# Will this change to a Trainium2 kernel pass its check?

The kernel runs 3 model parts in a row (unet, rnnt, qwen05) on the 8 cores of one Trainium2 chip. It is written with Tile and Bass and kept as a source tree under src/, which a build step joins into one file. The check builds it, runs it in the instruction-level simulator with the race detector on, and compares the outputs with a reference. The source before the change passes.

## The change

~~~diff
--- a/src/qwen05/config.py
+++ b/src/qwen05/config.py
@@ -9,5 +9,6 @@
 HID = 608
 HT = ((0, 128), (128, 128), (256, 128), (384, 128), (512, 96))
 EPS = 1e-6
+FILL = 8
 MASKED = -(2.0**100)
 
--- a/src/qwen05/tables.py
+++ b/src/qwen05/tables.py
@@ -1,5 +1,6 @@
 from concourse import mybir
 from src.common import columns
+from src.common import fill
 from src.common import order
 from src.common.arena import BF16
 from src.qwen05 import config as cf
@@ -19,11 +20,12 @@
         s.pool.up(g.affine_select(out=p.mask[:], in_=p.mask[:], pattern=[[-1, 128]], compare_op=ALU.is_ge, fill=cf.MASKED, base=0, channel_multiplier=1))
         for i in range(2):
             s.pool.up(g.tensor_copy(p.fold[:, i, 16 * i : 16 * i + 16], p.same[:]))
-def loaded(k, p):
+def loaded(k, p, filler):
     nc, v, pairs = k.nc, k.nc.vector, k.arena.pairs
     dve = [p.cols, *p.angles, *p.angles4, p.cos, p.sin, *pairs[2:]]
-    with order.section(k, pe=[p.rows, k.c.ident, *p.angles4, *pairs[2:]], dve=dve) as s:
+    with order.section(k, pe=[p.rows, filler, k.c.ident, *p.angles4, *pairs[1:]], dve=dve) as s:
         s.dve.wait(s.dve, columns.to_columns(k, s, p.cols[:], p.rows[:], 7))
+        fill.emit(k, k.arena.banks(2), filler, cf.FILL)
         for i in (0, 2):
             s.dve.up(v.tensor_scalar_mul(p.cols[:, i : i + 1], p.cols[:, i : i + 1], 0.125))
         for n, (src, wide, out, signs) in enumerate(((p.angles[0], p.angles4[0], p.cos, (1, 1)), (p.angles[1], p.angles4[1], p.sin, (-1, 1)))):
--- a/src/rnnt/config.py
+++ b/src/rnnt/config.py
@@ -9,6 +9,6 @@
 BANKS = ((3, 4, 5), (6, 7, 0))
 UP = 10
 EPS = 1e-5
-FILL = (8, 9)
+FILL = 8
 VECTORS = (("b_in", 20), ("b_mup", 10), ("g_m", 5), ("b_m", 5))
 
--- a/src/rnnt/layer.py
+++ b/src/rnnt/layer.py
@@ -20,9 +20,8 @@
             parts[line] = parts.get(line, []) + tensors
     with order.section(k, **parts) as s:
         project.emit(k, s, p)
-        fill.emit(k, k.arena.banks(6), p.w_in, cf.FILL[0])
+        fill.emit(k, k.arena.banks(6), p.w_in, cf.FILL)
         down.emit(k, s, p, xs, up.emit(k, s, p))
-    fill.run(k, k.arena.pairs[3], p.w_in, cf.FILL[1])
 def send(k, p):
     down.send(k, p)
 
--- a/src/schedule.py
+++ b/src/schedule.py
@@ -30,7 +30,7 @@
             send(rnnt_load.fourth(k, r) + qwen_load.projections(k, w[0], 0) + qwen_load.mixed(k, w[0], 0))
     def in_qwen(i, stage):
         if stage == "start":
-            qwen_tables.loaded(k, q)
+            qwen_tables.loaded(k, q, r.w_in)
         elif i == 0 and stage == "columns":
             rnnt_layer.send(k, r)
         elif i == 0 and stage == "project a":
~~~

## Review

The diff drops a fill just before send in src/rnnt/layer.py, adds one to loaded in src/qwen05/tables.py and passes r.w_in to loaded. Where are fill, the FILL constants and w_in defined and used across src/, and which other places call them?

~~~text
$ grep -rnE 'fill\.(emit|run)|import fill|FILL|w_in\b|def (emit|run)\(' src
src/qwen05/down.py:4:def run(k, h, w, i):
src/qwen05/norm.py:41:def run(k, p, h, gain, sums=None):
src/qwen05/layer.py:11:def run(k, p, weights, sums, during):
src/qwen05/project.py:7:def run(k, p, h, w, turned=False):
src/qwen05/mixed.py:5:def run(k, h, w, then=norm.Nothing()):
src/qwen05/columns.py:7:def emit(k, s, h):
src/qwen05/columns.py:17:def run(k, h):
src/qwen05/fold.py:4:def run(k, p, h, gain=None):
src/qwen05/up.py:7:def run(k, p, h, w, tiles):
src/qwen05/finish.py:1:def run(k, h):
src/qwen05/heads.py:14:def run(k, p, h, other=norm.Nothing()):
src/schedule.py:13:def run(tc, ins, outs):
src/schedule.py:20:            send(unet_load.second(k, u) + rnnt_load.w_in(k, r, 0, 2))
src/schedule.py:25:            send(rnnt_load.w_in(k, r, 2, 5) + unet_load.fourth(k, u) + rnnt_load.first(k, r) + rnnt_load.second(k, r))
src/common/fill.py:3:def emit(k, bank, w, count):
src/common/fill.py:9:def run(k, pair, w, count):
src/common/groupnorm.py:8:def run(k, s, parts, h, outs, t, gain, bias, func, bank, pending=None):
src/common/attend.py:14:def run(k, s, items, p, pt, soft, mask, beside=lambda s, step: None):
src/rnnt/drive.py:6:def run(k, p, x, xrows):
src/rnnt/drive.py:8:    with order.section(k, pe=[p.w_in, x, *pairs[:2]], dve=[p.drive, p.cols, p.xb, xrows, p.bias, *pairs[:2]]) as s:
src/rnnt/drive.py:14:                mm = matmul.accumulate(k, ps[:, m * 64 : m * 64 + 64], ((p.w_in[:, t, at : at + 128], x[:, t, 0 : cf.ROWS]) for t in range(cf.KT)), gate=m0 == m == 0)
src/rnnt/down.py:9:def emit(k, s, p, xs, hid):
src/rnnt/first.py:5:def run(k, p):
src/rnnt/config.py:12:FILL = (8, 9)
src/rnnt/lstm.py:16:def run(k, p):
src/rnnt/layer.py:1:from src.common import fill
src/rnnt/layer.py:18:    for uses in (project.uses(k, p), up.uses(k, p), down.uses(k, p, xs), dict(pe=[p.w_in])):
src/rnnt/layer.py:23:        fill.emit(k, k.arena.banks(6), p.w_in, cf.FILL[0])
src/rnnt/layer.py:25:    fill.run(k, k.arena.pairs[3], p.w_in, cf.FILL[1])
src/rnnt/project.py:9:def emit(k, s, p):
src/rnnt/plan.py:7:        self.w_in, self.w_back = put("r_win", [128, 5, 2560], BF16), put("r_wback", [128, 5, 2560], BF16)
src/rnnt/up.py:9:def emit(k, s, p):
src/rnnt/load.py:6:def w_in(k, p, lo, hi):
src/rnnt/load.py:7:    return [matrix(p.w_in, k.group("rnnt_")["w_in"])[lo:hi]]
src/unet/config.py:9:FILL = (4, 4, 3, 2)
src/unet/layer.py:1:from src.common import fill
src/unet/layer.py:8:def run(k, p, during):
src/unet/layer.py:22:    fill.run(k, pairs[2], p.zeros, cf.FILL[3])
src/unet/project.py:17:def emit(k, s, p):
src/unet/leave.py:7:def run(k, p):
(45 lines in all)
~~~

The grep placed emit and run in src/common/fill.py at lines 3 and 9, w_in in src/rnnt/plan.py line 7, with callers in the rnnt and unet layers. What do emit and run issue, on which engine, and does run hold a section or a wait that emit lacks?

~~~text
$ cat -n src/common/fill.py | sed -n '1,20p'
1	from src.common import order
2	from src.common.arena import F32
3	def emit(k, bank, w, count):
4	    cols = w[:] if len(w.shape) == 2 else w[:].rearrange("p a b -> p (a b)")
5	    ident = k.c.ident32 if w.dtype == F32 else k.c.ident
6	    for _ in range(count):
7	        mm = k.nc.tensor.matmul(bank, lhsT=ident[:], rhs=cols[:, 0:512], start=True, stop=True)
8	    return mm
9	def run(k, pair, w, count):
10	    with order.section(k, pe=[w, k.c.ident32 if w.dtype == F32 else k.c.ident, pair]) as s:
11	        s.pe.up(emit(k, pair[:, 0, :], w, count))
~~~

In src/common/fill.py emit issues only tensor matmuls into the given bank and signals nothing, while run opens a section and raises s.pe on the last matmul. In src/qwen05/tables.py, named by the diff, which tensor and vector instructions stand before and after the inserted emit, and which banks do they use?

~~~text
$ cat -n src/qwen05/tables.py | sed -n '1,60p'
1	from concourse import mybir
2	from src.common import columns
3	from src.common import order
4	from src.common.arena import BF16
5	from src.qwen05 import config as cf
6	ALU = mybir.AluOpType
7	def fixed(k, p):
8	    g = k.nc.gpsimd
9	    with order.section(k, pool=[p.mask, p.perm, p.fold, k.c.ident, k.c.ident32, p.same]) as s:
10	        s.pool.up(g.memset(p.mask[:], 0.0))
11	        for b in range(4):
12	            s.pool.up(g.tensor_copy(p.perm[:, b * 32 : b * 32 + 32], k.c.ident[:, (b ^ 1) * 32 : (b ^ 1) * 32 + 32]))
13	        s.pool.up(g.memset(p.fold[:], 0.0))
14	        s.pool.up(g.tensor_copy(p.same[:], k.c.ident32[:, 0:16]))
15	        s.pool.own()
16	        for r in range(1, 8):
17	            s.pool.up(g.tensor_tensor(out=p.same[:], in0=p.same[:], in1=k.c.ident32[:, 16 * r : 16 * r + 16], op=ALU.add))
18	            s.pool.own()
19	        s.pool.up(g.affine_select(out=p.mask[:], in_=p.mask[:], pattern=[[-1, 128]], compare_op=ALU.is_ge, fill=cf.MASKED, base=0, channel_multiplier=1))
20	        for i in range(2):
21	            s.pool.up(g.tensor_copy(p.fold[:, i, 16 * i : 16 * i + 16], p.same[:]))
22	def loaded(k, p):
23	    nc, v, pairs = k.nc, k.nc.vector, k.arena.pairs
24	    dve = [p.cols, *p.angles, *p.angles4, p.cos, p.sin, *pairs[2:]]
25	    with order.section(k, pe=[p.rows, k.c.ident, *p.angles4, *pairs[2:]], dve=dve) as s:
26	        s.dve.wait(s.dve, columns.to_columns(k, s, p.cols[:], p.rows[:], 7))
27	        for i in (0, 2):
28	            s.dve.up(v.tensor_scalar_mul(p.cols[:, i : i + 1], p.cols[:, i : i + 1], 0.125))
29	        for n, (src, wide, out, signs) in enumerate(((p.angles[0], p.angles4[0], p.cos, (1, 1)), (p.angles[1], p.angles4[1], p.sin, (-1, 1)))):
30	            for b in range(4):
31	                count = s.dve.up(v.tensor_scalar_mul(wide[:, :, b, :], src[:], float(signs[b % 2])))
32	            s.pe.wait(s.dve, count)
33	            ps = k.arena.banks(5 + n).bitcast(BF16)
34	            for i in range(4):
35	                mm = nc.tensor.transpose(ps[:, i * 128 : i * 128 + 128], wide[:, i, :, :].rearrange("p b c -> p (b c)"), k.c.ident[:])
36	            s.dve.wait(s.pe, s.pe.up(mm))
37	            s.dve.up(v.tensor_copy(out[:], ps[:, 0:512]))
~~~

The diff names k.arena.banks(2) and pairs[1:]; where are banks, pairs and the section helper defined, and which other lines use banks?

~~~text
$ grep -rnE 'def (banks|section|to_columns|accumulate)|pairs =|\.banks\b|banks\(|class .*(Section|Line|Arena)' src
src/qwen05/norm.py:35:def section(k, other, pe, act, dve):
src/qwen05/tables.py:23:    nc, v, pairs = k.nc, k.nc.vector, k.arena.pairs
src/qwen05/tables.py:33:            ps = k.arena.banks(5 + n).bitcast(BF16)
src/qwen05/up.py:9:    pairs = [k.arena.pairs[(tiles.start + m) % 4] for m in range(len(hts))]
src/qwen05/heads.py:15:    pairs = k.arena.pairs
src/common/arena.py:30:class Arena:
src/common/arena.py:35:        self.pairs = [self.nc.alloc_psum_tensor(f"banks{i}", [128, 2, BANK], F32) for i in range(4)]
src/common/arena.py:36:    def banks(self, n):
src/common/order.py:2:class Line:
src/common/order.py:14:class Lines:
src/common/order.py:23:def section(k, **uses):
src/common/columns.py:2:def to_columns(k, s, cols, rows, bank):
src/common/columns.py:4:    ps = k.arena.banks(bank)
src/common/matmul.py:1:def accumulate(k, out, terms, start=True, stop=True, gate=False):
src/common/groupnorm.py:13:    ps = k.arena.banks(bank)
src/common/attend.py:15:    nc, pairs, banks = k.nc, k.arena.pairs, k.arena.banks
src/common/attend.py:40:            it, ps, rows = items[n], banks(4 + n % 2).bitcast(BF16), items[n].q.shape[1]
src/common/attend.py:43:            turned[n] = s.pe.up(turn.blocks(k, banks(4 + n % 2), [p[n % 2][0:rows, r * 128 : r * 128 + 128] for r in range(tiles)], rows))
src/common/attend.py:52:            ps, w = banks(6 + n % 2)[0:rows, 0:64], soft[0:rows, n, :]
src/rnnt/drive.py:7:    v, pairs = k.nc.vector, k.arena.pairs
src/rnnt/drive.py:11:            ps, n = k.arena.banks(b), m1 - m0
src/rnnt/first.py:6:    nc, pairs, banks = k.nc, k.arena.pairs, k.arena.banks
src/rnnt/first.py:10:            s.dve.wait(s.pe, s.pe.up(turn.blocks(k, banks(bank), [rows[:, m * 128 : m * 128 + 128] for m in range(cf.KT)], cf.SEQ)))
src/rnnt/first.py:11:            s.dve.up(nc.vector.tensor_copy(out[:], turn.view(banks(bank), 128, cf.KT * cf.SEQ)))
src/rnnt/lstm.py:9:            k.arena.banks(bank)[:, 0 : (m1 - m0) * 16], lhsT=k.c.ident32[:], rhs=p.drive[:, i, m0:m1, :].rearrange("p m s -> p (m s)"), start=True, stop=False)
src/rnnt/lstm.py:11:    ps = k.arena.banks(bank)
src/rnnt/lstm.py:17:    nc, v, a, pairs = k.nc, k.nc.vector, k.nc.scalar, k.arena.pairs
src/rnnt/lstm.py:30:            infor, cand, outg = (k.arena.banks(b) for b in banks)
src/rnnt/layer.py:23:        fill.emit(k, k.arena.banks(6), p.w_in, cf.FILL[0])
src/rnnt/up.py:7:    pairs = k.arena.pairs[1:]
src/rnnt/up.py:10:    nc, v, banks, n = k.nc, k.nc.vector, k.arena.banks, cf.ROWS
src/rnnt/up.py:13:    s.dve.wait(s.pe, s.pe.up(turn.blocks(k, banks(2), tiles, n)))
src/rnnt/up.py:14:    ps = turn.view(banks(2), 128, cf.KT * n)
src/rnnt/up.py:21:        ps, bias = banks(4 + m % 4)[:, m // 4 * n : m // 4 * n + n], p.col["b_mup"][:, m : m + 1]
src/unet/layer.py:9:    pairs = k.arena.pairs
src/unet/project.py:40:        ps = k.arena.banks(4 + b)
src/unet/project.py:47:    ps = k.arena.banks(7)[:, 0 : cf.MINE]
src/unet/leave.py:8:    nc, banks, pairs = k.nc, k.arena.banks, k.arena.pairs
src/unet/leave.py:12:        s.dve.wait(s.pe, s.pe.up(turn.blocks(k, banks(0), [*pairs_of_heads, p.last[:]], n)))
src/unet/leave.py:13:        s.pe.wait(s.dve, s.dve.up(nc.vector.tensor_copy(p.mixt[:].rearrange("p r t -> p (r t)"), turn.view(banks(0), 128, 5 * n))))
(48 lines in all)
~~~

The diff puts emit on bank 2 after the to_columns call, line 26 of the source before the change, and before the scalings, with no s.pe.up for the fill; the grep placed section in src/common/order.py line 23. How does the section credit a tensor for the engines listed?

~~~text
$ cat -n src/common/order.py | sed -n '1,60p'
1	from contextlib import contextmanager
2	class Line:
3	    def __init__(self, tc, engine, name):
4	        self.engine, self.sem, self.n = engine, tc.alloc_semaphore(name), 0
5	    def up(self, inst):
6	        inst.then_inc(self.sem, 1)
7	        self.n += 1
8	        return self.n
9	    def wait(self, other, n):
10	        if n > 0:
11	            self.engine.wait_ge(other.sem, n)
12	    def own(self):
13	        self.wait(self, self.n)
14	class Lines:
15	    def __init__(self, tc):
16	        nc = tc.nc
17	        self.pe, self.act, self.dve = Line(tc, nc.tensor, "pe"), Line(tc, nc.scalar, "act"), Line(tc, nc.vector, "dve")
18	        self.pool = Line(tc, nc.gpsimd, "pool")
19	        self.early = []
20	    def finished(self, line, n, *tensors):
21	        self.early.append((line, n, tensors))
22	@contextmanager
23	def section(k, **uses):
24	    done, lines = {}, k.lines
25	    lines.early = []
26	    for name in uses:
27	        getattr(lines, name).n = 0
28	    with k.tc.tile_critical(done=done):
29	        yield lines
30	        for line, n, tensors in [(getattr(lines, e), getattr(lines, e).n, t) for e, t in uses.items()] + lines.early:
31	            done.setdefault((line.sem, n), []).extend(t[:] for t in tensors)
~~~

Bank 2 and r_win must be placed: the earlier grep gave pairs and banks in src/common/arena.py lines 35 and 36. How does the arena put tensors in SBUF, and which may share bytes with another?

~~~text
$ cat -n src/common/arena.py | sed -n '1,60p'
1	from concourse import mybir
2	F32, BF16 = mybir.dt.float32, mybir.dt.bfloat16
3	BYTES = {F32: 4, BF16: 2}
4	BANK = 512
5	KB = 1024
6	SIZE = 207 * KB + 512
7	REGIONS = {
8	    "consts": (0, 1.75),
9	    "tables": (1.75, 12.5),
10	    "unet weights": (12.5, 27.5),
11	    "rnnt rows": (12.5, 15.25),
12	    "qwen first": (15.25, 22.5),
13	    "rnnt weights": (27.5, 109),
14	    "unet gathers": (54, 62),
15	    "unet convs": (62, 68.5),
16	    "qwen weights 1": (27.5, 70.5),
17	    "qwen half 0": (70.75, 97.75),
18	    "qwen shared": (97.75, 109),
19	    "qwen half 1": (109, 141.5),
20	    "unet work": (109, 145.5),
21	    "rnnt work": (109, 141.5),
22	    "rnnt vectors": (145.5, 151.5),
23	    "rnnt slots": (141.5, 151.75),
24	    "unet slots": (151.75, 161.75),
25	    "qwen weights 0": (162, 205),
26	    "zeros": (162, 164),
27	    "angles": (205, 207.5),
28	    "qwen slots": (162, 190),
29	}
30	class Arena:
31	    def __init__(self, tc):
32	        self.nc = tc.nc
33	        self.slab = self.nc.alloc_sbuf_tensor("arena", [128, SIZE], mybir.dt.uint8)
34	        self.base = self.nc.sbuf_base - SIZE
35	        self.pairs = [self.nc.alloc_psum_tensor(f"banks{i}", [128, 2, BANK], F32) for i in range(4)]
36	    def banks(self, n):
37	        return self.pairs[n // 2][:, n % 2, :]
38	    def region(self, name):
39	        return Region(self, *(int(kb * KB) for kb in REGIONS[name]))
40	class Region:
41	    def __init__(self, arena, at, end):
42	        self.arena, self.at, self.end = arena, at, end
43	    def __call__(self, name, shape, dtype):
44	        size = BYTES[dtype]
45	        for n in shape[1:]:
46	            size *= n
47	        at, self.at = self.at, self.at + -(-size // 32) * 32
48	        assert at % 32 == 0 and self.at <= self.end, (name, self.at / KB, self.end / KB)
49	        return self.arena.nc.alloc_sbuf_tensor_at(name, list(shape), dtype, offset=self.arena.base + at)
~~~

The diff passes r.w_in into qwen_tables.loaded at stage start of in_qwen. In src/schedule.py, when is that stage reached relative to the w_in loads that the first grep showed at lines 20 and 25, and what loads are sent before it that could overlay w_in?

~~~text
$ cat -n src/schedule.py | sed -n '1,70p'
1	from src.common.kernel import Kernel
2	from src.qwen05 import layer as qwen_layer
3	from src.qwen05 import load as qwen_load
4	from src.qwen05 import plan as qwen_plan
5	from src.qwen05 import tables as qwen_tables
6	from src.rnnt import layer as rnnt_layer
7	from src.rnnt import load as rnnt_load
8	from src.rnnt import plan as rnnt_plan
9	from src.unet import layer as unet_layer
10	from src.unet import load as unet_load
11	from src.unet import plan as unet_plan
12	MOVES = 49
13	def run(tc, ins, outs):
14	    k = Kernel(tc, ins, outs)
15	    u, r, q = unet_plan.Plan(k), rnnt_plan.Plan(k), qwen_plan.Plan(k)
16	    w = [qwen_plan.Weights(k, i) for i in range(2)]
17	    send = k.stream.send
18	    def in_unet(stage):
19	        if stage == "conv1":
20	            send(unet_load.second(k, u) + rnnt_load.w_in(k, r, 0, 2))
21	            qwen_tables.fixed(k, q)
22	        elif stage == "conv2":
23	            send(unet_load.third(k, u))
24	        elif stage == "heads":
25	            send(rnnt_load.w_in(k, r, 2, 5) + unet_load.fourth(k, u) + rnnt_load.first(k, r) + rnnt_load.second(k, r))
26	    def in_rnnt(stage):
27	        if stage == "drive":
28	            send(rnnt_load.third(k, r) + qwen_load.vectors(k, q))
29	        elif stage == "steps":
30	            send(rnnt_load.fourth(k, r) + qwen_load.projections(k, w[0], 0) + qwen_load.mixed(k, w[0], 0))
31	    def in_qwen(i, stage):
32	        if stage == "start":
33	            qwen_tables.loaded(k, q)
34	        elif i == 0 and stage == "columns":
35	            rnnt_layer.send(k, r)
36	        elif i == 0 and stage == "project a":
37	            send(qwen_load.up(k, w[0], 0) + qwen_load.down(k, w[0], 0))
38	        elif i == 0 and stage == "up a":
39	            k.store(1, r.slots, range(4))
40	            send(qwen_load.projections(k, w[1], 1) + qwen_load.mixed(k, w[1], 1))
41	        elif i == 0 and stage == "down a":
42	            send(qwen_load.up(k, w[1], 1) + qwen_load.down(k, w[1], 1))
43	    with tc.manual_schedule(), k.x.open(u.shared + r.shared + q.shared, MOVES):
44	        send(unet_load.first(k, u))
45	        k.table("Silu")
46	        unet_layer.run(k, u, in_unet)
47	        k.table("Sigmoid")
48	        rnnt_layer.steps(k, r, u.y, u.yrows, in_rnnt)
49	        k.table("Exp")
50	        k.store(0, u.slots, range(6))
51	        rnnt_layer.mlp(k, r, q.halves)
52	        qwen_layer.run(k, q, w, r.sums, in_qwen)
53	        for h in q.halves:
54	            k.store(2, h.slots, h.tiles)
~~~

src/common/order.py lines 30 and 31 credit each engine's listed tensors at its last count, and src/common/arena.py overlaps rnnt weights with qwen weights 1, half 0 and shared. Hazards: w_in overwritten before tables, bank 2 shared, uncredited matmuls. Where exactly does src/rnnt/plan.py place w_in?

~~~text
$ cat -n src/rnnt/plan.py | sed -n '1,50p'
1	from src.common.arena import BF16, F32
2	from src.rnnt.config import VECTORS
3	COUNT = sum(n for _, n in VECTORS)
4	class Plan:
5	    def __init__(self, k):
6	        put = k.arena.region("rnnt weights")
7	        self.w_in, self.w_back = put("r_win", [128, 5, 2560], BF16), put("r_wback", [128, 5, 2560], BF16)
8	        self.w_o = put("r_wo", [128, 5, 640], BF16)
9	        self.w_up, self.w_down = put("r_wup", [128, 5, 1280], BF16), put("r_wdown", [128, 10, 640], BF16)
10	        put = k.arena.region("rnnt vectors")
11	        self.rows, self.cols = put("r_rows", [COUNT, 128], BF16), put("r_cols", [128, COUNT], F32)
12	        self.bias = put("r_bias", [64, 2, 640], BF16)
13	        self.hc = [put("r_h0", [16, 640], BF16), put("r_c0", [16, 640], BF16)]
14	        put = k.arena.region("rnnt rows")
15	        self.yrows, self.yout = put("r_yrows", [64, 640], BF16), put("r_yout", [64, 640], BF16)
16	        put = k.arena.region("rnnt work")
17	        self.state0, self.cell = put("r_state0", [128, 80], BF16), put("r_cell", [128, 80], F32)
18	        self.drive = put("r_drive", [128, 4, 20, 16], F32)
19	        self.sig, self.sigo = put("r_sig", [128, 160], F32), put("r_sigo", [128, 80], F32)
20	        self.cand, self.out = put("r_cand", [128, 80], F32), put("r_out", [128, 80], F32)
21	        self.fc, self.ig = put("r_fc", [128, 80], F32), put("r_ig", [128, 80], F32)
22	        self.trail = put("r_trail", [128, 5, 64], BF16)
23	        self.xb, self.x1 = put("r_xb", [64, 2, 320], F32), put("r_x1", [64, 2, 320], F32)
24	        self.stats, self.mv, self.w = put("r_stats", [64, 2, 6], F32), put("r_mv", [64, 2], F32), put("r_w", [64, 4], F32)
25	        self.sums = put("r_sums", [64, 2], F32)
26	        self.hn, self.h = put("r_hn", [64, 640], BF16), put("r_h", [128, 5, 64], BF16)
27	        self.hid = put("r_hid", [128, 10, 64], BF16)
28	        self.slots = k.arena.region("rnnt slots")("r_slots", [64, 8, 640], BF16)
29	        self.shared = [self.slots]
30	        at, self.col = 0, {}
31	        for name, n in VECTORS:
32	            self.col[name] = self.cols[:, at : at + n]
33	            at += n
~~~

src/schedule.py line 33 runs the tables at stage start of qwen_layer.run, while line 40 sends layer 1 weights later, at stage up a. In src/qwen05/layer.py, which sections come before and after stage start, and does the start stage occur for both halves or layers?

~~~text
$ cat -n src/qwen05/layer.py | sed -n '1,50p'
1	from src.qwen05 import columns
2	from src.qwen05 import down
3	from src.qwen05 import finish
4	from src.qwen05 import fold
5	from src.qwen05 import heads
6	from src.qwen05 import mixed
7	from src.qwen05 import norm
8	from src.qwen05 import project
9	from src.qwen05 import up
10	FIRST, LAST = slice(0, 3), slice(3, 5)
11	def run(k, p, weights, sums, during):
12	    a, b = p.halves
13	    for h in (a, b):
14	        norm.run(k, p, h, 0, sums)
15	    during(0, "start")
16	    for i, w in enumerate(weights):
17	        if i == 0:
18	            columns.run(k, a)
19	            during(i, "columns")
20	        project.run(k, p, a, w, turned=True)
21	        during(i, "project a")
22	        if i:
23	            fold.run(k, p, b, 2 * i)
24	        heads.run(k, p, a)
25	        project.run(k, p, b, w)
26	        mixed.run(k, a, w)
27	        heads.run(k, p, b, norm.Beside(k, p, a, 2 * i + 1))
28	        k.table("Silu")
29	        up.run(k, p, a, w, FIRST)
30	        during(i, "up a")
31	        mixed.run(k, b, w, norm.Beside(k, p, b, 2 * i + 1))
32	        up.run(k, p, a, w, LAST)
33	        down.run(k, a, w, 0)
34	        during(i, "down a")
35	        down.run(k, a, w, 1)
36	        up.run(k, p, b, w, FIRST)
37	        fold.run(k, p, a, 2 if i == 0 else None)
38	        if i:
39	            finish.run(k, a)
40	        up.run(k, p, b, w, LAST)
41	        k.table("Exp")
42	        down.run(k, b, w, 0)
43	        if i == 0:
44	            columns.run(k, a)
45	        down.run(k, b, w, 1)
46	    fold.run(k, p, b)
47	    finish.run(k, b)
~~~

Line 26 of src/qwen05/tables.py waits on the result of to_columns before the fill; its definition is in src/common/columns.py line 2, and line 26 passes it bank 7. Which PE signal does it raise and what count does it return, and could the unsignalled fill matmuls alter any count?

~~~text
$ cat -n src/common/columns.py | sed -n '1,20p'
1	from src.common import turn
2	def to_columns(k, s, cols, rows, bank):
3	    n, width = rows.shape
4	    ps = k.arena.banks(bank)
5	    s.dve.wait(s.pe, s.pe.up(turn.blocks(k, ps, [rows], n)))
6	    return s.dve.up(k.nc.vector.tensor_copy(cols, turn.view(ps, width, n)))
~~~

src/rnnt/plan.py line 7 puts w_in first in rnnt weights, so 27.5 to 52.5 KB, overlapping only qwen weights 1 there; src/qwen05/layer.py line 15 precedes the layer loop; to_columns raises s.pe before the fill. How does the documentation state that tile_critical orders tensors across sections and engines?

~~~text
$ grep -rnE 'tile_critical|done=|done map|alloc_sbuf_tensor_at' docs
(library or docs, not printed)
~~~

The grep pointed to the done= passage at docs/trainium-docs/programming-models/02-tile.md lines 147 to 160, saying that a tile listed under several keys is finished once all of them are reached, and that tensors which alloc_sbuf_tensor_at puts on shared bytes under different names count as aliases. How are entry waits set?

~~~text
$ cat -n docs/trainium-docs/programming-models/02-tile.md | sed -n '116,175p'
(library or docs, not printed)
~~~

The passage answered the entry question: with done=, Tile holds an instruction of the body for earlier work on the tensors that this instruction accesses, and it makes code behind the section whose order hangs on the body's work on a listed tensor wait for the listed count; it leaves ordering inside the body to the kernel. The final PE count follows the fill in src/qwen05/tables.py. Unread: the stream code, turn.blocks and the norm sections. Does the changed kernel pass?

## Verdict

1. The change drops nine fill matmuls on pairs[3] after the rnnt MLP and puts eight on bank 2 inside loaded, reading r.w_in.
2. Overwritten w_in: src/rnnt/plan.py line 7 starts it at 27.5 KB, size 5 x 2560 x 2 = 25600 bytes = 25 KB, so it ends at 52.5 KB. In src/common/arena.py the other region there is qwen weights 1 (27.5 to 70.5). src/schedule.py lines 40 and 42 send w[1] at stages up a and down a, after start (src/qwen05/layer.py lines 15, 30 and 34). The two are placed by alloc_sbuf_tensor_at under different names, so at the edges of a body, and between instructions outside bodies, Tile orders them as aliases.
3. Bank 2 lies in pairs[1] (arena lines 36 and 37). src/rnnt/up.py lines 13 and 14 use it earlier. Tile makes the fill wait for that work, and pairs[1:] is now in the pe list, so code behind the section whose order hangs on the body's work on pairs[1] waits for the section's PE count.
4. Count: the fill raises nothing. PE raises 1 in to_columns and 1 in each of two loop passes, 3 in all, in old and new code. The last two raises follow the fill on PE, so count 3 covers its reads and writes. No wait value changes.
5. Blocking: PE raises to_columns' count before the fill, and the fill waits for earlier work alone, so no cycle appears.
6. Weighing most: the w[1] load over w_in, closed by w_in's pe listing and alias ordering. Open but likely harmless: the stream's queue code and the norm sections were not read.

Forecast: passes.

## The check

~~~text
tile_stack_unet_rnnt_qwen05.py: 50 modules, 1363 lines
Relative error of output 0 in the simulator: 2.676e-03
Relative error of output 1 in the simulator: 3.648e-03
Relative error of output 2 in the simulator: 4.122e-03
1 passed
~~~

## What the pass rests on

The changed kernel passed, so the closed hazards held. Safety seems to rest most on bank 2 being apart from bank 7, which to_columns uses for the vector copy just before the fill in src/qwen05/tables.py. Which bytes of its bank do turn.blocks and turn.view touch, and do their lines contain waits?

~~~text
$ grep -rnE '.*' src/common/turn.py
1:from src.common.arena import BF16
2:def blocks(k, bank, sources, width):
3:    ps = bank.bitcast(BF16)
4:    for i, src in enumerate(sources):
5:        p, q = src.shape
6:        last = k.nc.tensor.transpose(ps[0:q, i * width : i * width + p], src, k.c.ident[0:p, 0:p])
7:    return last
8:def view(bank, rows, cols):
9:    return bank.bitcast(BF16)[0:rows, 0:cols]
~~~

The fill's bank argument, in the changed src/qwen05/tables.py, is the natural place to remove the choice of bank 2. What do the changed lines around emit read now, and does the PE wait on the vector engine before the fill?

~~~text
$ cat -n src/qwen05/tables.py | sed -n '22,40p'
22	            s.pool.up(g.tensor_copy(p.fold[:, i, 16 * i : 16 * i + 16], p.same[:]))
23	def loaded(k, p, filler):
24	    nc, v, pairs = k.nc, k.nc.vector, k.arena.pairs
25	    dve = [p.cols, *p.angles, *p.angles4, p.cos, p.sin, *pairs[2:]]
26	    with order.section(k, pe=[p.rows, filler, k.c.ident, *p.angles4, *pairs[1:]], dve=dve) as s:
27	        s.dve.wait(s.dve, columns.to_columns(k, s, p.cols[:], p.rows[:], 7))
28	        fill.emit(k, k.arena.banks(2), filler, cf.FILL)
29	        for i in (0, 2):
30	            s.dve.up(v.tensor_scalar_mul(p.cols[:, i : i + 1], p.cols[:, i : i + 1], 0.125))
31	        for n, (src, wide, out, signs) in enumerate(((p.angles[0], p.angles4[0], p.cos, (1, 1)), (p.angles[1], p.angles4[1], p.sin, (-1, 1)))):
32	            for b in range(4):
33	                count = s.dve.up(v.tensor_scalar_mul(wide[:, :, b, :], src[:], float(signs[b % 2])))
34	            s.pe.wait(s.dve, count)
35	            ps = k.arena.banks(5 + n).bitcast(BF16)
36	            for i in range(4):
37	                mm = nc.tensor.transpose(ps[:, i * 128 : i * 128 + 128], wide[:, i, :, :].rearrange("p b c -> p (b c)"), k.c.ident[:])
38	            s.dve.wait(s.pe, s.pe.up(mm))
39	            s.dve.up(v.tensor_copy(out[:], ps[:, 0:512]))
~~~

The look showed transposes in src/common/turn.py starting at the bank's first column, and no wait in that file; in src/qwen05/tables.py the PE's first wait, line 34, comes after the fill at line 28. Only the fill's bank is changed here, from 2 to 7. Does the vector copy out of bank 7 then meet an unordered overwrite?

The choice of bank 2 for the fill keeps its PE writes away from bank 7, from which to_columns makes the vector engine copy the transposed rows into p.cols. The PE raises its count at the last transpose and waits for the vector engine at line 34, after the fill at line 28, so no wait holds the fill back until that copy is done. In bank 7 the fill's 512 columns cover the columns being copied, and Tile puts in no wait from one instruction of a tile_critical body to another. The race detector should report the matmul write against the vector read.

~~~diff
--- a/src/qwen05/tables.py
+++ b/src/qwen05/tables.py
@@ -25,7 +25,7 @@
     dve = [p.cols, *p.angles, *p.angles4, p.cos, p.sin, *pairs[2:]]
     with order.section(k, pe=[p.rows, filler, k.c.ident, *p.angles4, *pairs[1:]], dve=dve) as s:
         s.dve.wait(s.dve, columns.to_columns(k, s, p.cols[:], p.rows[:], 7))
-        fill.emit(k, k.arena.banks(2), filler, cf.FILL)
+        fill.emit(k, k.arena.banks(7), filler, cf.FILL)
         for i in (0, 2):
             s.dve.up(v.tensor_scalar_mul(p.cols[:, i : i + 1], p.cols[:, i : i + 1], 0.125))
         for n, (src, wide, out, signs) in enumerate(((p.angles[0], p.angles4[0], p.cos, (1, 1)), (p.angles[1], p.angles4[1], p.sin, (-1, 1)))):
~~~

Data race: the build likely succeeds, then the race detector should raise RaceCondition on PSUM bank 7 (tensor banks3), between a fill matmul from src/common/fill.py line 7 and the vector tensor_copy of src/common/columns.py line 6.

~~~text
tile_stack_unet_rnnt_qwen05.py: 50 modules, 1363 lines
E   concourse._compat.FailWithoutRetryException: tile_critical(done=...) section critical_1920_ (traced at src/common/order.py:28): no instruction of the body reads or writes banks1: name an access that no operand shows in a keepalive_nop (read) or clobber_nop (write) before it
1 failed
~~~

## Why

The change adds pairs[1] to the pe list of loaded in src/qwen05/tables.py. Only the fill on bank 2 accesses that pair in the body; src/common/arena.py names it banks1, and the other PSUM work there uses banks 7, 5 and 6. With the fill on bank 2 the check passed. With only its bank changed to 7, the section was refused because no instruction of its body reads or writes banks1. The runs do not isolate the ordering of w_in.

The try slipped in expecting the build to succeed while pairs[1] stayed listed without an access; no output was compared, and the suspected race on bank 7 remains untested.

In loaded, the lists passed, before and after the change, while each listed PSUM pair was accessed in the body, and failed once pairs[1] was not.

Read before the verdict: src/common/fill.py:1-20, src/qwen05/tables.py:1-60, src/common/order.py:1-60, src/common/arena.py:1-60, src/schedule.py:1-70, src/rnnt/plan.py:1-50, src/qwen05/layer.py:1-50, src/common/columns.py:1-20, docs/trainium-docs/programming-models/02-tile.md:116-175.
